# Will this change to a Trainium2 kernel pass its check?

The kernel runs 3 model parts in a row (fastc, vitl, phimoe) on the 8 cores of one Trainium2 chip. It is written with Tile and Bass and kept as a source tree under src/, which a build step joins into one file. The check builds it, runs it in the instruction-level simulator with the race detector on, and compares the outputs with a reference. The source before the change passes.

## The change

~~~diff
--- a/src/common/attend.py
+++ b/src/common/attend.py
@@ -9,7 +9,7 @@
     tc, nc, arena, n = kit.tc, kit.nc, kit.arena, s.name
     heads, tiles = len(s.heads), s.q_tiles
     if not hasattr(kit, "attend_flows"):
-        kit.attend_flows = Flows(kit, "at", ("fill", "red", "neg", "turn", "took", "home", "stack", "exp", "pv", "inv", "mix"))
+        kit.attend_flows = Flows(kit, "at", ("fill", "red", "neg", "turn", "took", "home", "stack", "exp", "pv", "inv", "mix"), last="home")
     ring = 3 if heads == 2 else 2
     rows, stack = (arena.banks(f"{n}_{kind}", [P, 512], F32, range(at, at + size)) for kind, at, size in (("rows", 0, ring), ("stack", 3, RING)))
     out, turned = arena.bank(n + "_out", [P, 512], F32, 6), arena.bank(n + "_turn", [P, 512], F32, 7)
@@ -25,6 +25,7 @@
     done = {}
     with tc.tile_critical(name=n, done=done):
         f = kit.attend_flows.start()
+        took = f.took if heads == 1 else f.home
         shifted, turns = {}, {"n": 0}
         def warm(n, bank):
             for _ in range(n):
@@ -39,7 +40,7 @@
             if heads == 1 and what == "back":
                 f.home.wait(nc.tensor, j)
             else:
-                f.took.wait(nc.tensor, turns["n"])
+                took.wait(nc.tensor, turns["n"])
                 turns["n"] += 1
             if what == "neg":
                 f.neg.wait(nc.tensor, j + 1)
@@ -55,7 +56,7 @@
             f.turn.up(inst)
         def put(j, g):
             at = stacks * j + sum(map(len, s.stacks[:g]))
-            f.took.wait(nc.tensor, shifted[j])
+            took.wait(nc.tensor, shifted[j])
             group = s.stacks[g]
             for k in range(len(group)):
                 f.exp.wait(nc.tensor, at + k - RING + 1)
@@ -98,15 +99,13 @@
                     at = fills * j + k
                     f.fill.wait(nc.vector, at + 1)
                     f.red.up(nc.vector.tensor_reduce(out=top[j % 3][:, k : k + 1], in_=rows[at % ring][:, 0 : hi - lo], axis=kit.X, op=Alu.max))
-                nc.vector.wait_ge(f.red.sem, fills * (j + 1))
+                f.red.force(nc.vector, fills * (j + 1))
                 view = top[j % 3][:].rearrange("p (a h) -> p h a", h=heads)
                 f.neg.up(nc.vector.tensor_reduce(out=negm[j % 3][:], in_=view, axis=kit.X, op=Alu.max, negate=True))
             if 0 <= j - 3 < tiles:
                 i = j - 3
                 f.pv.wait(nc.vector, i + 1)
-                nc.vector.reciprocal(inv[i % 2][:], s.sums(out)).then_inc(f.inv.sem, 1)
-                f.inv.count += 1
-                nc.vector.wait_ge(f.inv.sem, i + 1)
+                f.inv.force(nc.vector, f.inv.up(nc.vector.reciprocal(inv[i % 2][:], s.sums(out))))
                 view = mix[i % 2][:].rearrange("p (h e) -> p h e", h=heads)
                 f.mix.up(nc.vector.tensor_tensor(out=view, in0=s.values(out), in1=inv[i % 2][:].unsqueeze(2).to_broadcast([P, heads, E]), op=Alu.mult))
         nc.scalar.activation(out=negm[2][0:1, 0:1], in_=kit.ones[0:1, 0:1], func=Act.Exp)
@@ -116,11 +115,11 @@
                 turns += 1
                 f.turn.wait(nc.scalar, turns)
                 if what == "back":
-                    (f.home if heads == 1 else f.took).up(nc.scalar.activation(out=mixed(j), in_=back[0 : heads * E, 0:P], func=Act.Identity, bias=bias))
+                    f.home.up(nc.scalar.activation(out=mixed(j), in_=back[0 : heads * E, 0:P], func=Act.Identity, bias=bias))
                 elif heads == 1:
-                    f.took.up(nc.scalar.copy(out=s.row(j), in_=turned[E : E + 1, 0:P]))
+                    took.up(nc.scalar.copy(out=s.row(j), in_=turned[E : E + 1, 0:P]))
                 else:
-                    f.took.up(nc.scalar.copy(out=shift[j % 2][:], in_=turned[:, 0:P]))
+                    took.up(nc.scalar.copy(out=shift[j % 2][:], in_=turned[:, 0:P]))
             if what == "put":
                 at = stacks * j + sum(map(len, s.stacks[:g]))
                 f.pv.wait(nc.scalar, j - 2)
@@ -130,5 +129,5 @@
                     first = h * s.k_tiles + keys[0]
                     src = stack[(at + k) % RING][:, 0 : w * P].rearrange("p (i q) -> p i q", i=w)
                     f.exp.up(nc.scalar.activation(out=prob[j % 3][:, first : first + w, :], in_=src, func=Act.Exp, scale=s.scale))
-        done.update(kit.attend_flows.done("home" if heads == 1 else "took", [*used, *s.tiles, kit.ones, kit.ident, *([kit.first] if heads == 2 else [])]))
+        done.update(kit.attend_flows.done([*used, *s.tiles, kit.ones, kit.ident, *([kit.first] if heads == 2 else [])]))
 
--- a/src/common/exchange.py
+++ b/src/common/exchange.py
@@ -3,7 +3,10 @@
 class Opened:
     def __init__(self, kit, buffers, sets=1, **options):
         self.context = kit.tc.collective(replica_groups=GROUP, sems=sets, shared_outs=buffers, **options)
-        self.cc = self.context.__enter__()
+        self.cc, self.left = self.context.__enter__(), sets
+    def next(self):
+        self.left -= 1
+        return self.cc.sems[len(self.cc.sems) - self.left - 1]
     def close(self):
         self.context.__exit__(None, None, None)
 def scatter(kit, *sets, opened=None):
@@ -13,11 +16,12 @@
 def _run(kit, sets, form, opened):
     opened = opened or Opened(kit, [move[0] for moves in sets for move in moves], len(sets))
     cc = opened.cc
-    for sem, moves in zip(cc.sems, sets):
-        total = 0
+    for moves in sets:
+        sem, total = opened.next(), 0
         for dst, dst_dims, src, src_dims, *sizes in moves:
             sizes = {"R": CORES, "S": CORES} | (sizes[0] if sizes else {})
             total += cc.remote_dma_broadcast_einops(dst, src, remote_sem=sem, sizes=sizes, **{form: f"R {src_dims} -> S {dst_dims}"})
         cc.wait_inc(sem, total, acquire=[move[0] for move in moves])
-    opened.close()
+    if not opened.left:
+        opened.close()
 
--- a/src/common/flow.py
+++ b/src/common/flow.py
@@ -1,22 +1,25 @@
 class Flow:
-    def __init__(self, sem):
-        self.sem, self.count, self.seen = sem, 0, {}
+    def __init__(self, sem, base=0):
+        self.sem, self.base, self.count, self.seen = sem, base, 0, {}
     def up(self, inst, by=1):
         inst.then_inc(self.sem, by)
         self.count += by
         return self.count
+    def force(self, engine, n):
+        engine.wait_ge(self.sem, self.base + n)
+        self.seen[id(engine)] = max(n, self.seen.get(id(engine), 0))
     def wait(self, engine, n):
         if self.seen.get(id(engine), 0) < n:
-            engine.wait_ge(self.sem, n)
-            self.seen[id(engine)] = n
+            self.force(engine, n)
 class Flows:
-    def __init__(self, kit, prefix, names):
-        self.sems = {name: kit.tc.alloc_semaphore(f"{prefix}_{name}") for name in names}
+    def __init__(self, kit, prefix, names, last):
+        self.last = last
+        self.now = {name: Flow(kit.tc.alloc_semaphore(f"{prefix}_{name}")) for name in names}
     def start(self):
-        self.now = {name: Flow(sem) for name, sem in self.sems.items()}
+        self.now = {name: Flow(f.sem, 0 if name == self.last else f.base + f.count) for name, f in self.now.items()}
         return self
     def __getattr__(self, name):
         return self.now[name]
-    def done(self, last, tiles):
-        return {(f.sem, f.count): list(tiles) if name == last else [] for name, f in self.now.items() if f.count}
+    def done(self, tiles):
+        return {(self.now[self.last].sem, self.now[self.last].count): list(tiles)}
 
--- a/src/common/stream.py
+++ b/src/common/stream.py
@@ -10,11 +10,11 @@
         self.kit, self.loads = kit, loads
         self.tiles, self.next, self.released, self.finished = {}, 0, 0, set()
         self.sems = [kit.tc.alloc_semaphore(f"stream{i}") for i in range(FLIGHTS)]
-        self.arrived = None
+        self.arrived = self.cap = None
     def arrival(self, tile, ap):
         self.arrived = tile, ap
     def refill(self, upto=None):
-        limit = min(len(self.loads), self.released + SLOTS, upto or len(self.loads))
+        limit = min(len(self.loads), self.released + SLOTS, upto or self.cap or len(self.loads))
         while self.next < limit:
             self._issue()
     def _issue(self):
--- a/src/phimoe/last.py
+++ b/src/phimoe/last.py
@@ -9,11 +9,14 @@
         self.kit, self.env, self.vit, self.big, self.small = kit, env, vit, big, small
         self.every = big.tile("l_every", [P, 8, KC, C.B], BF, at=0)
         self.opened = Opened(kit, [self.every[:]])
-    def send(self, h, x):
+    def send(self, h):
         kit, nc = self.kit, self.kit.nc
         mine = self.small.tile("l_mine", [P, KC, C.B], BF)
         nc.vector.tensor_copy(mine[:], h[:, :, P - C.B :])
         gather(kit, [(self.every[:], "p R k c", mine[:], "p k c")], opened=self.opened)
+        self.env.stream.arrival(self.every, self.every[0:1, 7, 0, 0:1])
+    def keep(self, x):
+        kit, nc = self.kit, self.kit.nc
         self.parts = self.big.tile("l_parts", [P, 8, KC * C.B], BF, at=4096)
         self.opened = Opened(kit, [self.parts[:]])
         self.x = self.small.tile("l_x", [P, KC * P], BF)
@@ -43,6 +46,7 @@
         nc.vector.tensor_scalar(out=part[:], in0=out[:].rearrange("p k c -> p (k c)"), scalar1=1.0 / SLOPE, scalar2=None, op0=Alu.mult)
         gather(kit, [(self.parts[:], "p R c", part[:], "p c")], opened=self.opened)
         env.stream.arrival(self.parts, self.parts[0:1, 0, 0:1])
+        env.stream.cap = None
     def total(self):
         kit, nc = self.kit, self.kit.nc
         out = kit.arena.bank("l_total", [P, KC, C.B], F32, TOTAL)
--- a/src/phimoe/layer.py
+++ b/src/phimoe/layer.py
@@ -56,8 +56,8 @@
     keys, env.y1 = env.keys, low.tile("l_y1", [P, 8, C.B], BF)
     last, norm, qkv = Last(kit, env, vit, big, small), Norm(kit, env, small), Qkv(kit, env, small)
     attn, end = Attention(kit, env, late, small), Finish(kit, env, big, small)
-    return {
-        0: [lambda: last.send(vit.h, x)],
+    return last.send, {
+        0: [lambda: last.keep(x)],
         2: [attn.clear],
         8: [last.up],
         10: [last.down],
--- a/src/vitl/attn.py
+++ b/src/vitl/attn.py
@@ -22,6 +22,7 @@
     scatter(kit, [(mine[:], "p R c", mixed[:], "p S c")])
     meanwhile()
     env.stream.arrival(mine, mine[0:1, 0, 0:1])
+    env.stream.cap = 34
     env.stream.refill()
     x = keep.tile("v_x1", [P, C.D], F32)
     for s in range(2):
--- a/src/vitl/layer.py
+++ b/src/vitl/layer.py
@@ -24,7 +24,7 @@
     keep = arena.right.restart()
     qkv(kit, env, y0, arena.left.restart(), keep, rest)
     env.stream.arrival(env.v, env.v[0:1, 0, 2:3])
-    env.stream.refill(upto=32)
+    env.stream.refill(upto=31)
     publish()
     def at_exchange():
         load_table(kit, Act.Silu)
@@ -32,8 +32,9 @@
         spread_row(kit, env.b_down[:], env.row_down, 6, "b_down")
         meanwhile()
     x = attention(kit, env, y0, arena.left.restart(), keep, at_exchange)
-    steps = beside(x)
-    start(kit, env, x, arena.left.restart())
+    send, steps = beside(x)
+    start(kit, env, x, arena.left.restart(), send)
+    env.stream.cap = 36
     full = arena.ring.tile("y1_full", [P, 8, C.D], BF, at=8 * 1024)
     mlp(kit, env, arena.left, arena.keep, steps, Publisher(kit, full))
 class Publisher:
@@ -42,10 +43,12 @@
     def meet(self, half):
         cols = slice(half * 512, (half + 1) * 512)
         self.opened = meet(self.kit, [self.full[:, :, cols]], stream=f"y1{half}")
+    def store(self, y1, half):
+        cols = slice(half * 512, (half + 1) * 512)
+        self.kit.nc.sync.dma_start(out=self.kit.outs[1][0:P, cols], in_=y1[:, cols])
     def send(self, y1, half):
         kit, nc, full, cols = self.kit, self.kit.nc, self.full, slice(half * 512, (half + 1) * 512)
         rows = kit.outs[1][:, :].rearrange("(r p) c -> p r c", p=P)
-        nc.sync.dma_start(out=rows[:, 0, cols], in_=y1[:, cols])
         store = lambda: nc.sync.dma_start(out=rows[:, 1:8, cols], in_=full[:, 1:8, cols])
         collect(kit, [(lambda r: full[:, r, cols], full[:, :, cols], y1[:, cols])], then=store, engines=(POOL, SP), opened=self.opened)
 
--- a/src/vitl/mlp.py
+++ b/src/vitl/mlp.py
@@ -1,13 +1,14 @@
 from concourse import bass
-from src.common.base import BF, F32, P, Act, Alu
+from src.common.base import BF, F32, P, SP, Act, Alu
 from src.common.norm import normed
 from src.vitl import config as C
 from src.vitl.plan import MLP_NORM as NORM, MLP_PRE as PRE, MLP_OUT as OUT
 ALL = slice(0, P)
 LAG = 2
-def start(kit, env, x, zone):
+def start(kit, env, x, zone, send):
     nc, cols = kit.nc, env.cols
     env.h = normed(kit, zone, NORM, [lambda: x[:]], [[(ALL, ALL, ALL)]], P, C.KC, lambda c: cols("g_m", c), lambda c: cols("b_m", c), C.EPS, "vm", idle=((12, 7),))
+    send(env.h)
     env.bias = zone.tile("vm_bias", [P, 32], F32)
     twice = cols.tile[:, cols.at["b_up"] : cols.at["b_up"] + 64]
     nc.gpsimd.tensor_scalar(out=env.bias[:], in0=twice[:, bass.ds(kit.pid * 4, 32)], scalar1=C.SLOPE, scalar2=None, op0=Alu.mult)
@@ -24,33 +25,34 @@
     def finish(half):
         part = slice(half * 512, (half + 1) * 512)
         nc.vector.scalar_tensor_tensor(out=y1[:, part], in0=ys[half][:], scalar=1.0 / C.SLOPE, in1=env.xb[:, part], op0=Alu.mult, op1=Alu.add)
-        publisher.send(y1, half)
-    with kit.tc.manual_schedule(engines={kit.PE}):
-        for m in range(32 + LAG):
-            if m < 32:
-                up = stream.get(f"vu{m // 4}")[:].rearrange("p (k n) -> p k n", k=8)
-                pre = arena.bank(f"vm_pre{m}", [P, P], F32, PRE[m % 3])
-                for c in range(C.KC):
-                    nc.tensor.matmul(pre[:], lhsT=up[:, c, (m % 4) * P : (m % 4 + 1) * P], rhs=env.h[:, c, :], start=c == 0, stop=c == C.KC - 1)
-                nc.scalar.activation(out=hid[:, m, :], in_=pre[:], func=Act.Silu, scale=C.SLOPE, bias=env.bias[:, m : m + 1])
-            if m == 31:
-                publisher.meet(0)
-            if m >= LAG:
-                down(m - LAG, 0)
-                if m - LAG < 8:
-                    down(m - LAG, 1)
-            for step in beside.get(m, ()) if m < 32 else ():
-                step()
-            if m % 4 == 3 and m >= 7:
-                stream.done(f"vu{(m - 4) // 4}")
-            if m >= LAG and (m - LAG) % 8 == 7:
-                stream.done(f"vl{(m - LAG) // 8 * 2}")
-            if m == 11:
-                stream.done("vr0")
-            stream.refill()
-        stream.done("vu7")
+        publisher.store(y1, half)
+    for m in range(32 + LAG):
+        if m < 32:
+            up = stream.get(f"vu{m // 4}")[:].rearrange("p (k n) -> p k n", k=8)
+            pre = arena.bank(f"vm_pre{m}", [P, P], F32, PRE[m % 3])
+            for c in range(C.KC):
+                nc.tensor.matmul(pre[:], lhsT=up[:, c, (m % 4) * P : (m % 4 + 1) * P], rhs=env.h[:, c, :], start=c == 0, stop=c == C.KC - 1)
+            nc.scalar.activation(out=hid[:, m, :], in_=pre[:], func=Act.Silu, scale=C.SLOPE, bias=env.bias[:, m : m + 1])
+        if m == 31:
+            publisher.meet(0)
+        if m >= LAG:
+            down(m - LAG, 0)
+            if m - LAG < 8:
+                down(m - LAG, 1)
+        for step in beside.get(m, ()) if m < 32 else ():
+            step()
+        if m % 4 == 3 and m >= 7:
+            stream.done(f"vu{(m - 4) // 4}")
+        if m >= LAG and (m - LAG) % 8 == 7:
+            stream.done(f"vl{(m - LAG) // 8 * 2}")
+        if m == 11:
+            stream.done("vr0")
         stream.refill()
+    stream.done("vu7")
+    stream.refill()
+    with kit.tc.manual_schedule(engines={SP}):
         finish(0)
+        publisher.send(y1, 0)
         publisher.meet(1)
         for m in range(8, 32):
             down(m, 1)
@@ -59,4 +61,5 @@
         finish(1)
         for step in beside[64]:
             step()
+        publisher.send(y1, 1)
 
--- a/src/vitl/qkv.py
+++ b/src/vitl/qkv.py
@@ -21,7 +21,8 @@
     nc, cols, stream, arena = kit.nc, env.cols, env.stream, kit.arena
     env.q, env.k, env.v = keep.tile("vq", [P, 8, P], BF), keep.tile("vk", [P, 8, P], BF), keep.tile("vv", [P, 8, SLOT], BF)
     nc.gpsimd.memset(env.v[:], 1.0)
-    opened = Opened(kit, [env.q[:], env.k[:]])
+    recv = env.v[:, :, 2 : 2 + 2 * C.E]
+    opened = Opened(kit, [env.q[:], env.k[:], recv], 3)
     h = hidden(kit, env, y0, zone)
     sends, i = {}, 0
     for n in "qk":
@@ -37,9 +38,7 @@
             else:
                 nc.scalar.activation(out=sends[n][:, m, :], in_=out[:], func=Act.Identity, bias=cols("b_" + n, m))
         stream.done(f"v{n}0", f"v{n}1")
-    scatter(kit, [(env.q[:], "p R c", sends["q"][:], "p S c"), (env.k[:], "p R c", sends["k"][:], "p S c")], opened=opened)
-    recv = env.v[:, :, 2 : 2 + 2 * C.E]
-    opened = Opened(kit, [recv])
+        scatter(kit, [((env.q if n == "q" else env.k)[:], "p R c", sends[n][:], "p S c")], opened=opened)
     between()
     send = zone.tile("s_v", [P, 8, P], BF)
     for s in range(2):
~~~

## Review

The change touches semaphores in flow.py, collective openings in exchange.py, stream caps, and the order of sends in vitl and phimoe. Which waits and increments does attend.py have in its first 80 lines, and which of them use counts from Flows?

~~~text
$ cat -n src/common/attend.py | sed -n '1,80p'
1	from src.common.base import BF, F32, P, Act, Alu
2	from src.common.flow import Flows
3	E = 64
4	RING = 3
5	class Shape:
6	    def __init__(self, **fields):
7	        self.__dict__.update(fields)
8	def attend(kit, s, zone, mixed, bias):
9	    tc, nc, arena, n = kit.tc, kit.nc, kit.arena, s.name
10	    heads, tiles = len(s.heads), s.q_tiles
11	    if not hasattr(kit, "attend_flows"):
12	        kit.attend_flows = Flows(kit, "at", ("fill", "red", "neg", "turn", "took", "home", "stack", "exp", "pv", "inv", "mix"))
13	    ring = 3 if heads == 2 else 2
14	    rows, stack = (arena.banks(f"{n}_{kind}", [P, 512], F32, range(at, at + size)) for kind, at, size in (("rows", 0, ring), ("stack", 3, RING)))
15	    out, turned = arena.bank(n + "_out", [P, 512], F32, 6), arena.bank(n + "_turn", [P, 512], F32, 7)
16	    back = turned if heads == 2 else arena.bank(n + "_back", [P, 512], F32, 2)
17	    fills, stacks = sum(map(len, s.fills)), sum(map(len, s.stacks))
18	    top = [zone.tile(f"{n}_top{i}", [P, fills], F32) for i in range(3)]
19	    negm = [zone.tile(f"{n}_negm{i}", [P, heads], BF) for i in range(3)]
20	    shift = [zone.tile(f"{n}_shift{i}", [P, P], BF) for i in range(2)] if heads == 2 else []
21	    prob = [zone.tile(f"{n}_prob{i}", [P, heads * s.k_tiles, P], BF) for i in range(3)]
22	    inv = [zone.tile(f"{n}_inv{i}", [P, heads], F32) for i in range(2)]
23	    mix = [zone.tile(f"{n}_mix{i}", [P, heads * E], BF) for i in range(2)]
24	    used = [*rows, *stack, out, turned, *([back] if heads == 1 else []), *top, *negm, *shift, *prob, *inv, *mix]
25	    done = {}
26	    with tc.tile_critical(name=n, done=done):
27	        f = kit.attend_flows.start()
28	        shifted, turns = {}, {"n": 0}
29	        def warm(n, bank):
30	            for _ in range(n):
31	                nc.tensor.matmul(bank, lhsT=kit.ones[:, 0:P], rhs=kit.ones[:, 0 : bank.shape[1]], start=True, stop=True)
32	        def fill(j, g):
33	            at = fills * j + sum(map(len, s.fills[:g]))
34	            for k, (h, lo, hi) in enumerate(s.fills[g]):
35	                f.red.wait(nc.tensor, at + k - ring + 1)
36	                dst = rows[(at + k) % ring][:, 0 : hi - lo]
37	                f.fill.up(nc.tensor.matmul(dst, lhsT=s.raw(h, j), rhs=s.keys(h)[:, lo:hi], start=True, stop=True))
38	        def turn(j, what):
39	            if heads == 1 and what == "back":
40	                f.home.wait(nc.tensor, j)
41	            else:
42	                f.took.wait(nc.tensor, turns["n"])
43	                turns["n"] += 1
44	            if what == "neg":
45	                f.neg.wait(nc.tensor, j + 1)
46	                shifted[j] = turns["n"]
47	                if heads == 1:
48	                    inst = nc.tensor.matmul(turned[E : E + 1, 0:P], lhsT=negm[j % 3][:], rhs=kit.ident[:], start=True, stop=True)
49	                else:
50	                    for h, base in enumerate(s.heads):
51	                        inst = nc.tensor.matmul(turned[base : base + E, 0:P], lhsT=negm[j % 3][:, h : h + 1].to_broadcast([P, E]), rhs=kit.ident[:], start=True, stop=True)
52	            else:
53	                f.mix.wait(nc.tensor, j + 1)
54	                inst = nc.tensor.matmul(back[0 : heads * E, 0:P], lhsT=mix[j % 2][:], rhs=kit.ident[:], start=True, stop=True)
55	            f.turn.up(inst)
56	        def put(j, g):
57	            at = stacks * j + sum(map(len, s.stacks[:g]))
58	            f.took.wait(nc.tensor, shifted[j])
59	            group = s.stacks[g]
60	            for k in range(len(group)):
61	                f.exp.wait(nc.tensor, at + k - RING + 1)
62	            banks = [stack[(at + k) % RING] for k in range(len(group))]
63	            if heads == 2:
64	                for (h, keys), bank in zip(group, banks):
65	                    base, width = s.heads[h], len(keys)
66	                    rhs = shift[j % 2][base : base + E, :].unsqueeze(1).to_broadcast([E, width, P])
67	                    nc.tensor.matmul(bank[:, 0 : width * P], lhsT=kit.first[base : base + E, :], rhs=rhs, start=True, stop=False)
68	            for i in range(max(len(keys) for _, keys in group)):
69	                for (h, keys), bank in zip(group, banks):
70	                    if i < len(keys):
71	                        last = i == len(keys) - 1
72	                        inst = nc.tensor.matmul(bank[:, i * P : (i + 1) * P], lhsT=s.k(h, keys[i]), rhs=s.q(h, j), start=heads == 1, stop=heads == 1 or last)
73	                        if last:
74	                            f.stack.up(inst)
75	        def pv(j):
76	            f.exp.wait(nc.tensor, stacks * (j + 1))
77	            f.mix.wait(nc.tensor, j)
78	            for h in range(heads):
79	                for i in range(s.k_tiles):
80	                    inst = nc.tensor.matmul(out[:, h * (E + 1) : (h + 1) * (E + 1)], lhsT=prob[j % 3][:, h * s.k_tiles + i, :], rhs=s.value(h, i), start=i == 0, stop=i == s.k_tiles - 1)
~~~

The change adds a cap to the weight stream in stream.py. How does the stream order its loads, slots and arrivals in the source before the change?

~~~text
$ cat -n src/common/stream.py | sed -n '1,70p'
1	from src.common.arena import SLOTS
2	from src.common.base import BF, P
3	SLOT = 4096
4	FLIGHTS = 6
5	class Load:
6	    def __init__(self, key, *pieces):
7	        self.key, self.pieces = key, pieces
8	class Stream:
9	    def __init__(self, kit, loads):
10	        self.kit, self.loads = kit, loads
11	        self.tiles, self.next, self.released, self.finished = {}, 0, 0, set()
12	        self.sems = [kit.tc.alloc_semaphore(f"stream{i}") for i in range(FLIGHTS)]
13	        self.arrived = None
14	    def arrival(self, tile, ap):
15	        self.arrived = tile, ap
16	    def refill(self, upto=None):
17	        limit = min(len(self.loads), self.released + SLOTS, upto or len(self.loads))
18	        while self.next < limit:
19	            self._issue()
20	    def _issue(self):
21	        kit, load = self.kit, self.loads[self.next]
22	        tile = kit.arena.ring.tile(f"w{self.next}", [P, SLOT], BF, at=self.next % SLOTS * 2 * SLOT)
23	        self.tiles[load.key] = tile
24	        sem = self.sems[self.next % FLIGHTS]
25	        done = {}
26	        with kit.tc.tile_critical(name=f"load{self.next}", done=done):
27	            held = []
28	            if self.arrived is not None:
29	                held = [self.arrived[0]]
30	                kit.nc.sync.keepalive_nop([kit.nc.sync.lower_ap(self.arrived[1])])
31	                self.arrived = None
32	            for at, shape, ap, *base in load.pieces:
33	                base = base[0] if base else 0
34	                size = 1
35	                for n in shape:
36	                    size *= n
37	                dst = tile[base : base + ap.shape[0], at : at + size]
38	                if len(shape) == 2:
39	                    dst = dst.rearrange("p (a b) -> p a b", b=shape[1])
40	                kit.nc.sync.dma_start(out=dst, in_=ap).then_inc(sem, 16)
41	            done[(sem, 16 * len(load.pieces))] = [tile, *held]
42	        self.next += 1
43	    def get(self, key):
44	        return self.tiles[key]
45	    def done(self, *keys):
46	        self.finished.update(keys)
47	        while self.released < len(self.loads) and self.loads[self.released].key in self.finished:
48	            self.released += 1
~~~

The stream takes slot next modulo SLOTS and issues in order. Where does src/common/arena.py set SLOTS, the ring and the zones?

~~~text
$ grep -rnE '.*' src/common/arena.py
1:KB = 1024
2:SLOTS, SLOT_BYTES = 14, 8 * KB
3:PLAN = (("const", 12 * KB), ("rows", 11 * KB), ("ring", SLOTS * SLOT_BYTES), ("keep", 14 * KB), ("left", 19 * KB), ("right", 23 * KB))
4:BANK = 2 * KB
5:SIZE = {"dt.bfloat16": 2, "dt.float32": 4}
6:class Zone:
7:    def __init__(self, pool, name, start, size):
8:        self.pool, self.name, self.start, self.size, self.used, self.most = pool, name, start, size, 0, 0
9:    def tile(self, name, shape, dtype, at=None):
10:        width = SIZE[str(dtype)]
11:        for n in shape[1:]:
12:            width *= n
13:        at = self.used if at is None else at
14:        end = at + (width + 31) // 32 * 32
15:        assert end <= self.size, f"zone {self.name}: {name} ends at {end} of {self.size}"
16:        self.used = max(self.used, end)
17:        self.most = max(self.most, self.used)
18:        return self.pool.tile(list(shape), dtype, name=name, offset=self.start + at)
19:    def restart(self, at=0):
20:        self.used = at
21:        return self
22:    def part(self, start, size):
23:        assert start + size <= self.size
24:        return Zone(self.pool, f"{self.name}+{start}", self.start + start, size)
25:class Arena:
26:    def __init__(self, sbuf, psum):
27:        self.psum, self.zones, at = psum, {}, 0
28:        for name, size in PLAN:
29:            self.zones[name] = Zone(sbuf, name, at, size)
30:            at += size
31:    def __getattr__(self, name):
32:        return self.zones[name]
33:    def bank(self, name, shape, dtype, bank):
34:        return self.psum.tile(list(shape), dtype, name=name, offset=bank * BANK)
35:    def banks(self, name, shape, dtype, numbers):
36:        return [self.bank(f"{name}{i}", shape, dtype, n) for i, n in enumerate(numbers)]
~~~

SLOTS is 14, so loads are bound by released plus 14 and now by caps 34 and 36. Hazard one: a get in mlp.py of a load not yet issued under a cap. In which order do the loads stand, by key?

~~~text
$ grep -rnE 'Load\(|Stream\(|stream\.|\.loads|def .*load' src
src/vitl/layer.py:26:    env.stream.arrival(env.v, env.v[0:1, 0, 2:3])
src/vitl/layer.py:27:    env.stream.refill(upto=32)
src/vitl/mlp.py:22:        w = stream.get(f"v{'lr'[half]}{m // 8 * 2}")[:].rearrange("p (k n) -> p k n", k=8)
src/vitl/mlp.py:31:                up = stream.get(f"vu{m // 4}")[:].rearrange("p (k n) -> p k n", k=8)
src/vitl/mlp.py:45:                stream.done(f"vu{(m - 4) // 4}")
src/vitl/mlp.py:47:                stream.done(f"vl{(m - LAG) // 8 * 2}")
src/vitl/mlp.py:49:                stream.done("vr0")
src/vitl/mlp.py:50:            stream.refill()
src/vitl/mlp.py:51:        stream.done("vu7")
src/vitl/mlp.py:52:        stream.refill()
src/vitl/attn.py:24:    env.stream.arrival(mine, mine[0:1, 0, 0:1])
src/vitl/attn.py:25:    env.stream.refill()
src/vitl/attn.py:28:        w = env.stream.get(f"vo{s}")[:].rearrange("p (k n) -> p k n", k=8)
src/vitl/attn.py:32:    env.stream.done("vo0", "vo1")
src/vitl/attn.py:33:    env.stream.refill()
src/vitl/weights.py:6:def loads(kit):
src/vitl/weights.py:10:        out += [Load(f"v{n}{s}", (0, (8, 512), w[:, :, s * 512 : (s + 1) * 512])) for s in range(2)]
src/vitl/weights.py:14:        mlp[f"vu{s}"] = Load(f"vu{s}", (0, (8, 512), up[:, :, bass.ds(block * 512, 512)]))
src/vitl/weights.py:19:            mlp[f"v{half}{s}"] = Load(f"v{half}{s}", *pieces)
src/vitl/qkv.py:30:            w = stream.get(f"v{n}{m // 4}")[:].rearrange("p (k n) -> p k n", k=8)
src/vitl/qkv.py:39:        stream.done(f"v{n}0", f"v{n}1")
src/vitl/qkv.py:46:        w = stream.get(f"vv{s}")[:].rearrange("p (k n) -> p k n", k=8)
src/vitl/qkv.py:51:    stream.done("vv0", "vv1")
src/schedule.py:12:def all_loads(kit):
src/schedule.py:20:        stream = Stream(kit, all_loads(kit))
src/schedule.py:23:        stream.refill(upto=8)
src/common/warm.py:6:def load_table(kit, func):
src/common/stream.py:9:    def __init__(self, kit, loads):
src/common/stream.py:10:        self.kit, self.loads = kit, loads
src/common/stream.py:17:        limit = min(len(self.loads), self.released + SLOTS, upto or len(self.loads))
src/common/stream.py:21:        kit, load = self.kit, self.loads[self.next]
src/common/stream.py:47:        while self.released < len(self.loads) and self.loads[self.released].key in self.finished:
src/common/consts.py:36:def load_row(kit, zone, name, vector, engine):
src/common/consts.py:40:def load_column(kit, zone, name, vector, engine):
src/common/consts.py:55:    def load(self, zone, temp, bank, engine):
src/common/group.py:5:    def load(self, engine, moves, tiles):
src/phimoe/layer.py:44:    past = env.stream.get("kpast")[:].rearrange("p (n e) -> p n e", e=P)
src/phimoe/layer.py:51:    env.stream.done("kpast")
src/phimoe/last.py:23:        w = self.env.stream.get("vu0")[:].rearrange("p (k n) -> p k n", k=8)
src/phimoe/last.py:33:        halves = [env.stream.get(key)[:].rearrange("p (k n) -> p k n", k=8) for key in ("vl0", "vr0")]
(87 lines in all)
~~~

The top of the order is set by src/schedule.py, where line 23 refills to 8. How does it build the list of loads, and which kernels run before vitl?

~~~text
$ cat -n src/schedule.py | sed -n '1,70p'
1	from src.common.arena import Arena
2	from src.common.base import ACT, DVE, PE, POOL, Kit
3	from src.common.consts import constants
4	from src.common.stream import Stream
5	from src.fastc import layer as fastc
6	from src.fastc.weights import loads as fastc_loads
7	from src.phimoe import layer as phimoe
8	from src.phimoe.weights import loads as phimoe_loads
9	from src.vitl import layer as vitl
10	from src.vitl.weights import loads as vitl_loads
11	TAIL = "kpast vu0 vu1 vl0 vr0 vu2 vu3 vl2 pq0 pq1 pkv vu4 vl4 vu5 vpast vu6 po0 vu7 vl6 po1 vr2 vr4 vr6"
12	def all_loads(kit):
13	    head, loads = vitl_loads(kit)
14	    loads |= phimoe_loads(kit)
15	    return fastc_loads(kit.ins) + head + [loads[key] for key in TAIL.split()]
16	def run(tc, ins, outs):
17	    with tc.sbuf_pool(name="sbuf", bufs=1) as sbuf, tc.psum_pool(name="psum", bufs=1) as psum, tc.manual_schedule(engines={PE, POOL, DVE, ACT}):
18	        arena = Arena(sbuf, psum)
19	        kit = Kit(tc, ins, outs, arena)
20	        stream = Stream(kit, all_loads(kit))
21	        constants(kit)
22	        env = fastc.begin(kit, stream, arena.const, arena.right)
23	        stream.refill(upto=8)
24	        others = []
25	        def settle():
26	            others.extend((vitl.settle(kit, arena.const), phimoe.settle(kit, arena.const, arena.right)))
27	        def prepare():
28	            vitl.prepare(kit, others[0], stream, arena.const, arena.right)
29	            phimoe.prepare(kit, others[1], stream, arena.const, arena.right)
30	        def turn():
31	            others[0].cols.turn()
32	            phimoe.turn(kit, others[1], arena.const)
33	        y0, rest, publish = fastc.run(kit, env, settle, prepare, turn)
34	        vit, phi = others
35	        vitl.run(kit, vit, y0, rest, publish, lambda: phimoe.turn_keys(kit, phi), lambda x: phimoe.beside_mlp(kit, phi, vit, x))
~~~

The removal of ten semaphores from the done mapping rests on what tile_critical does with it. Which pages of docs/ say what done, wait_ge and reset of semaphores mean in a critical section?

~~~text
$ grep -rnE 'done=|tile_critical' docs
(library or docs, not printed)
~~~

The grep pointed to lines 118 to 160 of docs/trainium-docs/programming-models/02-tile.md. Hazard two is that waits on semaphores in done count from the section entry while unlisted ones keep an absolute value: what do these lines say of both kinds?

~~~text
$ cat -n docs/trainium-docs/programming-models/02-tile.md | sed -n '116,176p'
(library or docs, not printed)
~~~

Lines 147 to 161 of 02-tile.md say that listed values are relative to the section's entry: for a listed semaphore Tile keeps a running total as long as the context is open, and raises each wait_ge of the body by the total reached at the entry. They name no such addition for unlisted ones, so those likely stay absolute, which fits base 0 for last and cumulative bases elsewhere. Hazard three is the collective whose semaphores are taken one by one and whose context closes after the last set. Where does lib/ define the TileCollectiveContext and its sems?

~~~text
$ grep -rnE 'class TileCollective|def collective|shared_outs|alternate_barrier_sems|def wait_inc' lib/concourse
(library or docs, not printed)
~~~

Load order before TAIL comes from fastc_loads and vitl_loads. How many loads stand ahead of kpast, so that indices 31, 34 and 36 can be named?

~~~text
$ grep -rnE 'Load\(|for |return|def ' src/vitl/weights.py
4:def rows(ap):
5:    return ap.rearrange("(k p) n -> p k n", p=128)
6:def loads(kit):
8:    for n in ("q", "k", "v", "o"):
10:        out += [Load(f"v{n}{s}", (0, (8, 512), w[:, :, s * 512 : (s + 1) * 512])) for s in range(2)]
12:    for s in range(8):
14:        mlp[f"vu{s}"] = Load(f"vu{s}", (0, (8, 512), up[:, :, bass.ds(block * 512, 512)]))
15:    for s in range(0, 8, 2):
16:        for half in "lr":
18:            pieces = [(2048 * i, (4, 512), down[:, bass.ds((kit.pid + s + i) % 8 * 4, 4), cols]) for i in range(2)]
19:            mlp[f"v{half}{s}"] = Load(f"v{half}{s}", *pieces)
20:    return out, mlp
21:def columns(kit):
23:    for k in ("g_a", "b_a", "b_q", "b_k", "g_m", "b_m", "b_up"):
25:    return c.add("again", kit.ins["vitl_b_up"])
~~~

The fastc loads come first in schedule.py line 15. How many Load entries does the fastc folder build, and where does fastc release them or open collectives?

~~~text
$ grep -rnE 'Load\(|stream\.|for n|for s |Opened|meet|collect|scatter|gather|refill' src/fastc
src/fastc/layer.py:4:from src.common.rank0 import collect
src/fastc/layer.py:7:from src.fastc.attn import attention, meet_mixed
src/fastc/layer.py:42:    env.rows["g_out"], env.rows["b_out"] = (load_row(kit, temp, "row_" + n, ins["fastc_" + n], nc.gpsimd) for n in ("g_out", "b_out"))
src/fastc/layer.py:60:    env.stream.done("qk")
src/fastc/layer.py:61:    env.stream.refill(upto=17)
src/fastc/layer.py:62:    opened = meet_mixed(kit, env, arena.right.restart())
src/fastc/layer.py:69:        for n, bank in (("g_out", 2), ("b_out", 3)):
src/fastc/layer.py:77:    env.stream.refill()
src/fastc/layer.py:91:    collect(kit, moves, then=store)
src/fastc/attn.py:4:from src.common.exchange import Opened, scatter
src/fastc/attn.py:12:def meet_mixed(kit, env, keep):
src/fastc/attn.py:15:    opened = Opened(kit, [env.window[:]])
src/fastc/attn.py:37:    scatter(kit, moves, opened=opened)
src/fastc/attn.py:40:    env.stream.arrival(window, window[0:1, 0, 0:1])
src/fastc/attn.py:41:    env.stream.refill()
src/fastc/attn.py:43:    wo = env.stream.get("o")[:, 0:2048].rearrange("p (s n) -> p s n", s=4)
src/fastc/attn.py:47:    env.stream.done("o")
src/fastc/attn.py:48:    env.stream.refill()
src/fastc/conv.py:11:    w = env.stream.get("pw1")[:].rearrange("p (k n) -> p k n", k=4)
src/fastc/conv.py:32:        a, g = (kit.arena.bank(f"rest{s}", [P, C.KC, n], F32, REST[s]) for s in range(2))
src/fastc/conv.py:43:    env.stream.done("pw1")
src/fastc/conv.py:58:    w = env.stream.get("vp")[:, 2048:4096].rearrange("p (k n) -> p k n", k=4)
src/fastc/conv.py:61:    env.stream.done("vp")
src/fastc/conv.py:62:    env.stream.refill()
src/fastc/weights.py:11:        out.append([Load(f + "u0", (0, (4, 1024), up[:, :, 0:1024])), Load(f + "u1", (0, (4, 1024), up[:, :, 1024:2048])),
src/fastc/weights.py:12:                    Load(f + "d0", (0, (8, 512), down[:, 0:8])), Load(f + "d1", (0, (8, 512), down[:, 8:16]))])
src/fastc/weights.py:14:    mid = [Load("qk", (0, (4, 512), rows(w["q"])), (2048, (4, 512), rows(w["k"]))),
src/fastc/weights.py:15:           Load("vp", (0, (4, 512), rows(w["v"])), (2048, (4, 512), rows(w["pw2"]))),
src/fastc/weights.py:16:           Load("o", *((0, (4, 512), w["o"][64 * h : 64 * h + 64, :].rearrange("(s p) n -> p s n", p=16), 16 * h) for h in range(8))),
src/fastc/weights.py:17:           Load("pw1", (0, (4, 1024), rows(w["pw1"])))]
src/fastc/ffn.py:12:        return stream.get(f"{name}u{m // 8}")[:].rearrange("p (k n) -> p k n", k=4)[:, :, (m % 8) * 128 : (m % 8 + 1) * 128]
src/fastc/ffn.py:32:    stream.done(name + "u0", name + "u1")
src/fastc/ffn.py:35:    wd = [stream.get(f"{name}d{i}")[:].rearrange("p (k n) -> p k n", k=8) for i in range(2)]
src/fastc/ffn.py:38:    stream.done(name + "d0", name + "d1")
src/fastc/load.py:19:        for name in ("cos", "sin"):
src/fastc/qkv.py:2:from src.common.exchange import Opened, scatter
src/fastc/qkv.py:11:    w = env.stream.get("qk")[:].rearrange("p (t k n) -> p t k n", t=2, k=C.KC)
src/fastc/qkv.py:33:    wv = env.stream.get("vp")[:, 0:2048].rearrange("p (k n) -> p k n", k=4)
src/fastc/qkv.py:58:    opened = Opened(kit, [move[0] for moves in (early, then) for move in moves], 2)
src/fastc/qkv.py:69:    scatter(kit, early, then, opened=opened)
(41 lines in all)
~~~

Exchange.py calls wait_inc per set, as before, while later sets of the context are unsent; now other code can stand between the sets. Which rules do tile.py lines 727 onward give for wait_inc, release and open contexts?

~~~text
$ cat -n lib/concourse/tile.py | sed -n '727,806p'
(library or docs, not printed)
~~~

Lines 766 to 767 of tile.py ask that a core call wait_inc for a set only once its own sends belonging to that set have been called. Hazard four is the order of collect and store on SP, whose schedule becomes manual, against the ready signals. How does collect in src/common/rank0.py use engines, then and opened?

~~~text
$ cat -n src/common/rank0.py | sed -n '1,50p'
1	from concourse.libnrt import ArmIdentity
2	from concourse.replica_groups import get_cc_xor_peer_info
3	from src.common.base import CORES, POOL
4	from src.common.exchange import Opened
5	ARMS = 128
6	def route(logical):
7	    return get_cc_xor_peer_info(logical, logical % CORES)
8	def meet(kit, wholes, sets=1, stream=None):
9	    return Opened(kit, wholes, sets, alternate_barrier_sems=True, stream=stream)
10	def collect(kit, *sets, then=None, engines=(POOL,), stream=None, opened=None):
11	    opened = opened or meet(kit, [whole for moves in sets for _, whole, _ in moves], len(sets), stream)
12	    cc = opened.cc
13	    for arm in kit.tc.SwitchCoreId(list(engines), n=ARMS):
14	        rank = arm.logical % CORES
15	        if not rank:
16	            cc.wait_entry_barrier(synchronizes=[])
17	        for sem, moves in zip(cc.sems, sets):
18	            if rank:
19	                way = route(arm.logical)
20	                for place, _, part in moves:
21	                    cc.remote_dma(place(rank), part, remote_sem=sem, pid=way.peer_pid, routing_id=way.peer_routing_id, dma_engine_mask=way.peer_dma_mask)
22	            else:
23	                chip = [ArmIdentity(k, n=ARMS).logical for k in range(ARMS)]
24	                mates = [core for core in chip if core // CORES == arm.logical // CORES and core % CORES]
25	                count = len(moves) * sum(route(core).peer_dma_mask.bit_count() for core in mates)
26	                cc.wait_inc(sem, count, acquire=[whole for _, whole, _ in moves])
27	        if then and not rank:
28	            then()
29	    opened.close()
~~~

Collect closes its own context. The nesting of manual_schedule blocks, {SP} inside {PE, POOL, DVE, ACT}, stays open. Does the changed kernel pass with the hazards of flows, caps, collectives and engine order weighed?

## Verdict

1. Flows: ten semaphores leave done in attend.py and keep running counts. 02-tile.md lines 147 to 157 add the entry count to listed ones, so base 0 for home and base plus count for the rest both fit. With two heads turned is back, and home takes every increment of took. Listed home still carries the tiles. Closed.
2. exchange.py: next() gives slots 0, 1, 2 of the three-set context. tile.py lines 766 to 767 ask for a wait after the own sends of that set. The memset of env.v in qkv.py precedes the opening, so no peer write is lost. Closed.
3. Caps: schedule.py line 11 with 20 loads ahead puts pq1 and pkv at 29 and 30, slots 1 and 2, before y1_full at 8 KB is made, since 31 covers both. After vo and kpast, released is 21, limit 34. Step 0 issues 34 behind l_every, step 7 issues 35; the cap ends at step 10, and released allows index 36 only at step 11. No get misses. Closed.
4. last.send moves ahead of the bias; l_every is opened before start in both versions. Closed.
5. Engine order weighs most: Pool, DVE and ACT likely follow the written order in the loop, SP in the tail. Rank 0's store on SP in collect likely holds up none of its mates' sends. Nested regions were not read in full; this stays open, likely harmless.

Forecast: passes.

## The check

~~~text
tile_stack_fastc_vitl_phimoe.py: 41 modules, 1592 lines
Relative error of output 0 in the simulator: 3.739e-03
Relative error of output 1 in the simulator: 4.566e-03
Relative error of output 2 in the simulator: 6.089e-03
1 passed
~~~

## What the pass rests on

The changed kernel passed, with relative errors of 3.739e-03, 4.566e-03 and 6.089e-03. The carried base in Flows.start matters only if a second section runs. Which files of src/ call attend, and which read attend_flows?

~~~text
$ grep -rnE '\battend\(|attend_flows|Shape\(' src
src/vitl/attn.py:13:    shape = Shape(
src/vitl/attn.py:20:    attend(kit, shape, zone, lambda j: mixed[:, j, :], env.bv[:])
src/common/attend.py:8:def attend(kit, s, zone, mixed, bias):
src/common/attend.py:11:    if not hasattr(kit, "attend_flows"):
src/common/attend.py:12:        kit.attend_flows = Flows(kit, "at", ("fill", "red", "neg", "turn", "took", "home", "stack", "exp", "pv", "inv", "mix"), last="home")
src/common/attend.py:27:        f = kit.attend_flows.start()
src/common/attend.py:132:        done.update(kit.attend_flows.done([*used, *s.tiles, kit.ones, kit.ident, *([kit.first] if heads == 2 else [])]))
src/fastc/attn.py:22:    shape = Shape(
src/fastc/attn.py:29:    attend(kit, shape, zone, lambda j: mixed[:, SHIFT + j * P : SHIFT + (j + 1) * P], env.bv[:])
~~~

How do Flow and Flows.start read now?

~~~text
$ cat -n src/common/flow.py | sed -n '1,26p'
1	class Flow:
2	    def __init__(self, sem, base=0):
3	        self.sem, self.base, self.count, self.seen = sem, base, 0, {}
4	    def up(self, inst, by=1):
5	        inst.then_inc(self.sem, by)
6	        self.count += by
7	        return self.count
8	    def force(self, engine, n):
9	        engine.wait_ge(self.sem, self.base + n)
10	        self.seen[id(engine)] = max(n, self.seen.get(id(engine), 0))
11	    def wait(self, engine, n):
12	        if self.seen.get(id(engine), 0) < n:
13	            self.force(engine, n)
14	class Flows:
15	    def __init__(self, kit, prefix, names, last):
16	        self.last = last
17	        self.now = {name: Flow(kit.tc.alloc_semaphore(f"{prefix}_{name}")) for name in names}
18	    def start(self):
19	        self.now = {name: Flow(f.sem, 0 if name == self.last else f.base + f.count) for name, f in self.now.items()}
20	        return self
21	    def __getattr__(self, name):
22	        return self.now[name]
23	    def done(self, tiles):
24	        return {(self.now[self.last].sem, self.now[self.last].count): list(tiles)}
~~~

The grep showed two callers of attend, src/fastc/attn.py line 29 and src/vitl/attn.py line 20, and flow.py line 19 carries base plus count for every flow but the last. Does the kernel fail once that base is 0 for every flow, and in what form?

Line 19 of flow.py starts each unlisted flow of the second attend section at the count the first one left. The page read names a shift by Tile for listed semaphores only, so with base 0 the vitl section's waits on fill, red, neg, turn, stack, exp, pv, inv and mix can, at least in part, already be met by increments of the fastc section. The vector engine would then reduce a rows bank at attend.py line 99 onward before the tensor engine has filled it for vitl. The kernel should build, then fail on such an early read of PSUM.

~~~diff
--- a/src/common/flow.py
+++ b/src/common/flow.py
@@ -16,7 +16,7 @@
         self.last = last
         self.now = {name: Flow(kit.tc.alloc_semaphore(f"{prefix}_{name}")) for name in names}
     def start(self):
-        self.now = {name: Flow(f.sem, 0 if name == self.last else f.base + f.count) for name, f in self.now.items()}
+        self.now = {name: Flow(f.sem) for name, f in self.now.items()}
         return self
     def __getattr__(self, name):
         return self.now[name]
~~~

Bad read: the build should pass and the simulator should stop in the vitl attend section, likely at a vector reduce that reads a rows bank still uninitialized or last written through another tensor.

~~~text
tile_stack_fastc_vitl_phimoe.py: 41 modules, 1592 lines
E   concourse.bass_interp.WorkerFailure: Worker process crashed during simulation: 1 (exit code 1), 2 (exit code 1), 3 (exit code 1), 4 (exit code 1), 5 (exit code 1), 6 (exit code 1), 7 (exit code 1), 8 (exit code 1)
E   Worker 1 raised RuntimeError: Attempt to read data for psum tensor va_turn_2755 (id: 118) accessed memory that's potentially conflicting with
E     - warm_dw1_1859 (debug: Some(OpDebugInfo(OpDebugInfoData { op_name: None, tensorizer_id: None, filename: Some("tile_stack_fastc_vitl_phimoe.py"), lineno: Some(58), bass_funcname: Some("common_arena__Arena.bank"), kernel_name: Some("test_tile_stack_fastc_vitl_phimoe:timed_kernel"), 
E     - f2_y1_2111 (debug: Some(OpDebugInfo(OpDebugInfoData { op_name: None, tensorizer_id: None, filename: Some("tile_stack_fastc_vitl_phimoe.py"), lineno: Some(58), bass_funcname: Some("common_arena__Arena.bank"), kernel_name: Some("test_tile_stack_fastc_vitl_phimoe:timed_kernel"), 
E    [len(self.mem_ids) = 186]
E   caused by RuntimeError: in instruction I-3339: OpDebugInfo(OpDebugInfoData { op_name: None, tensorizer_id: None, filename: Some("tile_stack_fastc_vitl_phimoe.py"), lineno: Some(503), bass_funcname: Some("common_attend__attend"), kernel_name: Some("test_tile_stack_fastc_vitl_phimoe:timed_kernel"), 
E   (The other workers' errors are in this exception's `raised`, and on stderr.)
1 failed
~~~

## Why

In the changed kernel, Flows.done in src/common/flow.py lists only home, and Flows.start gives every other flow its earlier base plus count, which force adds to wait_ge. With this the kernel passed. With that base removed, all eight workers crashed; worker 1, the one printed, read va_turn in attend while its bytes potentially conflicted with earlier tensors. In the diff of attend.py, nc.scalar reads turned behind f.turn.wait, so the turn wait likely passed on increments of the first section. The run does not separate the other flows, nor test the caps, the three-set opening or the engine order. In these versions, the kernel passed where attend listed every counted flow in done, or listed home alone and carried a base for the others; it failed where the others were unlisted and had no base.

Read before the verdict: src/common/attend.py:1-80, src/common/stream.py:1-70, src/schedule.py:1-70, docs/trainium-docs/programming-models/02-tile.md:116-176, lib/concourse/tile.py:727-806, src/common/rank0.py:1-50.
